# Will this change to a Trainium2 kernel pass its check?

The kernel runs 3 model parts in a row (tinystar, lstm, stablelm) on the 8 cores of one Trainium2 chip. It is written with Tile and Bass and kept as a source tree under src/, which a build step joins into one file. The check builds it, runs it in the instruction-level simulator with the race detector on, and compares the outputs with a reference. The source before the change passes.

## The change

~~~diff
--- a/src/duet.py
+++ b/src/duet.py
@@ -15,8 +15,7 @@
     def hidden(self, s):
         self.keys.turn(s, 20)
     def wait(self, s):
-        for n in (0, 2):
-            heads.fold(s, self.arena, self.sl, n, 4 + n // 2)
+        heads.fold(s, self.arena, self.sl, 0, 4)
     def hand_over(self, s, ready):
         start.turned(s, self.arena, self.c, self.ls, ready)
 class Duet:
@@ -36,10 +35,11 @@
     def second_drive(self, s):
         self.drive(0, range(4), (1,))(s)
     def fold(self, s):
-        heads.fold(s, self.arena, self.sl, 1, 4)
+        for n in (1, 2):
+            heads.fold(s, self.arena, self.sl, n, 3 + n)
     def settle(self, s):
         s.pe.wait(s.dve, s.stated)
-    def pace(self, n, bank=5, cycles=600):
+    def pace(self, n, bank=5, cycles=240):
         def piece(s):
             pace(s, self.arena, bank, self.c.ident[:], self.ls.w_back[:, 0, :], n, cycles)
             s.done(s.pe, self.c.ident)
@@ -88,11 +88,12 @@
     def pieces(self):
         low, high, y0, y1 = (0, 1), (2, 3), list(self.outputs.y0.values()), self.outputs.y1
         return (
-            (self.second_drive, self.pump(3), self.drive(1, (0,)), self.settle, self.drive(1, (1,)), self.pace(3), self.turn(4)),
-            (self.drive(1, high), self.own_inputs, self.pump(2), self.settle, self.drive(2, low), self.own_rows(0), self.first_rows(0), self.turn(2)),
-            (self.pump(2), self.settle, self.drive(2, high), self.pace(2), self.decode.prepare, self.turn(2)),
-            (self.turned, self.own_rows(2), self.qkv(0), self.qkv(1), self.rotate, self.stored(*y0[:2])),
-            (self.own_columns, self.pump(4), self.queries, self.drive(3, low + high), self.scores(0), self.rows(0), self.own_rows(3)),
+            (self.second_drive, self.pump(3), self.settle, self.drive(1, low), self.pace(4), self.turn(4)),
+            (self.drive(1, high), self.own_inputs, self.pump(2), self.settle, self.drive(2, low), self.own_rows(0), self.first_rows(0), self.pace(3),
+             self.decode.prepare, self.turn(4)),
+            (self.pump(2), self.settle, self.drive(2, high), self.pace(5), self.turn(4)),
+            (self.turned, self.own_rows(2), self.qkv(0), self.qkv(1), self.stored(*y0[:2])),
+            (self.own_columns, self.pump(4), self.rotate, self.drive(3, low + high), self.own_rows(3), self.queries, self.scores(0), self.rows(0)),
             (self.pump(4), self.scores(1), self.qkv(2), self.scores(2), self.rows(1), self.weigh(0), self.weigh(1), self.rows(2), self.spread(0),
              self.own_rows(4), self.stored(*y0[2:4])),
             (self.pump(2), self.scores(3), self.mixed(0), self.rows(3), self.spread(1), self.weigh(2), self.mixed(1), self.own_rows(5), self.weigh(3),
@@ -113,7 +114,6 @@
         with Section(lanes, "start_state") as s:
             start.start_state(s, arena, c, ls)
             c.table(s, Act.Exp)
-            self.keys.turn(s, 4)
         for n, (pieces, sends) in enumerate(zip(self.pieces(), self.sends())):
             steps.run(lanes, arena, c, ls, n, self.exchange, pieces, sends, ahead.get(n, {}))
             if n == 2:
--- a/src/lstm/project.py
+++ b/src/lstm/project.py
@@ -12,7 +12,8 @@
         lane.mark(copy(out, src))
     lane.mark(copy(p.natural[:].rearrange("p (b r) -> p r b", r=8), c.ident[0:SEQS, 0:SEQS].rearrange("p (r b) -> p r b", r=8)))
     s.give(p.xown.name, lane)
-    s.done(lane, p.xown, p.natural, c.ident, *p.xt)
+    s.hand(lane, p.xown, p.natural)
+    s.done(lane, c.ident, *p.xt)
 def rows(s, arena, c, p, n, bank, lane):
     nc, i, t = s.lanes.nc, *divmod(n, 2)
     ps = arena.bank(bank)[0:SEQS, 0:P]
--- a/src/stablelm/heads.py
+++ b/src/stablelm/heads.py
@@ -1,7 +1,8 @@
 from src.common import moves, norm
-from src.common.types import P, Alu, Axis
+from src.common.types import Act, P, Alu, Axis
 from src.stablelm.config import BATCH, E, EPS, GROUPS, HEADS, KT, OWN, PER, ROT
 TURNED = (range(0, 5), range(5, 8))
+FOLD_ACT = (1, 3, 6)
 def twice(h):
     return (*TURNED[h], *(8 + k for k in TURNED[h]))
 def statistics(s, p):
@@ -30,14 +31,20 @@
     for k in range(KT):
         last = nc.tensor.matmul(ps, lhsT=p.shift[:, k:k + 1], rhs=w[:, k, :], start=k == 0, stop=k == KT - 1)
         if k % 4 == 3:
-            s.dve.wait(s.pe, s.pe.mark(last))
+            read = s.pe.mark(last)
             for i in range(k - 3, k + 1):
-                s.dve.mark(nc.vector.tensor_scalar(w[:, i, :], w[:, i, :], p.gain[:, i:i + 1], None, Alu.mult))
+                lane, gain = s.act if i % 8 in FOLD_ACT else s.dve, p.gain[:, i:i + 1]
+                lane.wait(s.pe, read)
+                if lane is s.act:
+                    lane.mark(nc.scalar.activation(w[:, i, :], w[:, i, :], Act.Identity, scale=gain))
+                else:
+                    lane.mark(nc.vector.tensor_scalar(w[:, i, :], w[:, i, :], gain, None, Alu.mult))
     s.dve.mark(nc.vector.tensor_copy(p.bias[row, cols], ps))
     s.dve.wait_self()
     s.give(bank, s.dve, s.dve.mark(nc.vector.tensor_tensor(p.bias[64:65, cols], ps, p.bias[row, cols], Alu.subtract)))
     for lane in (s.pe, s.dve):
         s.done(lane, w, arena.pairs[bank // 2])
+    s.done(s.act, w, p.gain)
     s.done(s.pe, p.shift)
     s.done(s.dve, p.gain, p.bias)
 def project(s, arena, c, p, n):
@@ -74,7 +81,7 @@
     s.dve.mark(nc.vector.tensor_tensor(k, q, k, Alu.mult))
     s.dve.wait_self()
     s.dve.mark(nc.vector.tensor_reduce(p.stat[:, 7, :], k.rearrange("p (h e) -> p h e", e=E), axis=Axis.X, op=Alu.add))
-    moves.copy_after(s, s.act, p.qd[:], q, (s.dve, n))
+    s.give("qd", s.act, moves.copy_after(s, s.act, p.qd[:], q, (s.dve, n)))
     s.done(s.dve, p.qkv, p.rot, p.cs, p.stat)
     s.done(s.act, p.qkv, p.qd)
 def regroup(s, p, ps, values, out, picks, rows=slice(0, P)):
@@ -92,7 +99,7 @@
     return k
 def spread(s, arena, c, p, decode):
     ps = arena.bank16(6)[:, 0:2 * P]
-    s.claim(s.pe, 6)
+    s.claim(s.pe, 6, "qd")
     n = moves.turn(s, c, ps, [p.qd[:, t::2] for t in range(2)])
     for h, lane in enumerate((s.dve, s.act, s.dve, s.act)):
         rows = slice(h * PER, (h + 1) * PER)
@@ -101,6 +108,7 @@
         decode.note(s, lane, "queries")
         s.done(lane, p.qx, arena.pairs[3])
     s.claim(s.pe, 7)
+    s.dve.wait_self()
     s.give(7, s.dve, regroup(s, p, arena.bank(7), p.stat[:, 7, :], p.stat[:, 0, :], 0))
     s.done(s.pe, p.qd, c.ident, arena.pairs[3])
 
~~~

## Review

The diff touches heads.fold, the qd copy and spread in src/stablelm/heads.py. This look starts from those hunks: what does the fold claim, wait on and give, and which engine reads w?

~~~text
$ cat -n src/stablelm/heads.py | sed -n '1,80p'
1	from src.common import moves, norm
2	from src.common.types import P, Alu, Axis
3	from src.stablelm.config import BATCH, E, EPS, GROUPS, HEADS, KT, OWN, PER, ROT
4	TURNED = (range(0, 5), range(5, 8))
5	def twice(h):
6	    return (*TURNED[h], *(8 + k for k in TURNED[h]))
7	def statistics(s, p):
8	    norm.finish_stats(s, p, EPS, p.x, norm.beside(p.x[:]))
9	def centre(s, p):
10	    out, x = p.xn[:].rearrange("p (r n) -> p r n", n=P), norm.features(p.x[:])
11	    ready = [norm.centre(s, out[:, 4 * h:4 * h + 4], x[:, 4 * h:4 * h + 4], p) for h in range(2)]
12	    s.done(s.dve, p.mv, p.rstd, p.xn, p.x)
13	    return max(ready)
14	def turned(s, arena, c, p):
15	    for h, lane in enumerate((s.dve, s.act)):
16	        tiles = TURNED[h]
17	        s.claim(s.pe, 6 + h)
18	        n = moves.turn(s, c, arena.bank16(6 + h), [p.xn[:, k * P:(k + 1) * P] for k in tiles])
19	        out = p.ht[:, tiles[0]:tiles[-1] + 1, :].rearrange("p k b -> p (k b)")
20	        moves.copy_after(s, lane, out, arena.bank16(6 + h)[:, 0:len(tiles) * P], (s.pe, n))
21	        s.give(6 + h, lane)
22	        s.give(("ht", h), lane)
23	        s.done(lane, p.ht, arena.pairs[3])
24	    s.done(s.pe, p.xn, c.ident, arena.pairs[3])
25	def fold(s, arena, p, n, bank):
26	    nc, w, cols, row = s.lanes.nc, p.w[n], slice(n * OWN, (n + 1) * OWN), slice(32, 33)
27	    ps = arena.bank(bank)[row, 0:OWN]
28	    s.claim(s.pe, bank)
29	    s.arrived(s.pe, w)
30	    for k in range(KT):
31	        last = nc.tensor.matmul(ps, lhsT=p.shift[:, k:k + 1], rhs=w[:, k, :], start=k == 0, stop=k == KT - 1)
32	        if k % 4 == 3:
33	            s.dve.wait(s.pe, s.pe.mark(last))
34	            for i in range(k - 3, k + 1):
35	                s.dve.mark(nc.vector.tensor_scalar(w[:, i, :], w[:, i, :], p.gain[:, i:i + 1], None, Alu.mult))
36	    s.dve.mark(nc.vector.tensor_copy(p.bias[row, cols], ps))
37	    s.dve.wait_self()
38	    s.give(bank, s.dve, s.dve.mark(nc.vector.tensor_tensor(p.bias[64:65, cols], ps, p.bias[row, cols], Alu.subtract)))
39	    for lane in (s.pe, s.dve):
40	        s.done(lane, w, arena.pairs[bank // 2])
41	    s.done(s.pe, p.shift)
42	    s.done(s.dve, p.gain, p.bias)
43	def project(s, arena, c, p, n):
44	    nc = s.lanes.nc
45	    bank, cols = 6 + n % 2, slice(n * OWN, (n + 1) * OWN)
46	    s.claim(s.pe, bank)
47	    ps = arena.bank(bank)[:, 0:OWN]
48	    for h in range(2):
49	        s.claim(s.pe, ("ht", h))
50	        for k in twice(h):
51	            nc.tensor.matmul(ps, lhsT=p.ht[:, k % 8, :], rhs=p.w[n][:, k, :], start=k == 0, stop=False)
52	    k = s.pe.mark(nc.tensor.matmul(ps, lhsT=c.ones[:, 0:P], rhs=p.bias[:, cols], start=False, stop=True))
53	    s.give(p.w[n].name, s.pe, k)
54	    lane = s.dve if n % 2 else s.act
55	    s.give(bank, lane, moves.copy_after(s, lane, p.qkv[:, cols], ps, (s.pe, k)))
56	    s.give("qkv", lane)
57	    s.hand(s.pe, p.ht)
58	    s.done(s.pe, p.w[n], p.bias, c.ones, arena.pairs[3])
59	    s.done(lane, p.qkv, arena.pairs[3])
60	def rotate(s, p):
61	    nc = s.lanes.nc
62	    x = p.qkv[:, 0:2 * OWN].rearrange("p (h t r) -> p h t r", h=2 * HEADS, r=ROT)[:, :, 0:2, :]
63	    a, b = (p.rot[:, i, :].rearrange("p (h t r) -> p h t r", t=2, r=ROT) for i in range(2))
64	    s.claim(s.dve, "qkv")
65	    s.dve.wait_self()
66	    s.dve.mark(nc.vector.tensor_tensor(a, x, p.cs[:, 0:2, :].unsqueeze(1).to_broadcast([P, 2 * HEADS, 2, ROT]), Alu.mult))
67	    for t in range(2):
68	        one = p.cs[:, 2 + t:3 + t, :].to_broadcast([P, 2 * HEADS, ROT])
69	        s.dve.mark(nc.vector.tensor_tensor(b[:, :, t, :], x[:, :, 1 - t, :], one, Alu.mult))
70	    s.dve.wait_self()
71	    n = s.dve.mark(nc.vector.tensor_tensor(x, a, b, Alu.add))
72	    s.dve.wait_self()
73	    q, k = p.qkv[:, 0:OWN], p.qkv[:, OWN:2 * OWN]
74	    s.dve.mark(nc.vector.tensor_tensor(k, q, k, Alu.mult))
75	    s.dve.wait_self()
76	    s.dve.mark(nc.vector.tensor_reduce(p.stat[:, 7, :], k.rearrange("p (h e) -> p h e", e=E), axis=Axis.X, op=Alu.add))
77	    moves.copy_after(s, s.act, p.qd[:], q, (s.dve, n))
78	    s.done(s.dve, p.qkv, p.rot, p.cs, p.stat)
79	    s.done(s.act, p.qkv, p.qd)
80	def regroup(s, p, ps, values, out, picks, rows=slice(0, P)):
~~~

Lines 14 to 58 show that fold scales w on DVE, while project reads w after claims of a bank and ("ht", h), which DVE gives for h 0 and ACT for h 1. With the diff, ACT scales k 1, 3, 6 modulo 8, so ACT writes read by PE and the gain read by ACT are two open hazards. Lines 60 to 79 show the qd copy. Which helpers in src/duet.py run these?

~~~text
$ cat -n src/duet.py | sed -n '1,80p'
1	from src.common import norm
2	from src.common.order import Section
3	from src.common.types import Act
4	from src.common.warm import pace
5	from src.lstm import cell, project, start, steps
6	from src.lstm.config import FORGET, IN
7	from src.stablelm import attend, heads, load, output
8	class Early:
9	    def __init__(self, lanes, arena, c, ls, sl, keys, ins, vectors):
10	        self.arena, self.c, self.ls, self.sl, self.keys, self.ins, self.lane = arena, c, ls, sl, keys, ins, vectors
11	    def vectors(self, s):
12	        load.small(s, self.ins, self.sl, self.lane)
13	    def columns(self, s):
14	        load.columns(s, self.arena, self.c, self.sl, 4)
15	    def hidden(self, s):
16	        self.keys.turn(s, 20)
17	    def wait(self, s):
18	        for n in (0, 2):
19	            heads.fold(s, self.arena, self.sl, n, 4 + n // 2)
20	    def hand_over(self, s, ready):
21	        start.turned(s, self.arena, self.c, self.ls, ready)
22	class Duet:
23	    def __init__(self, lanes, arena, c, ls, sl, keys, stream, exchange):
24	        self.lanes, self.arena, self.c, self.ls, self.sl, self.stream, self.exchange = lanes, arena, c, ls, sl, stream, exchange
25	        self.keys, self.decode, self.own = keys, attend.Decode(lanes.nc, arena, c, sl), lanes.dma()
26	    def turn(self, n):
27	        return lambda s: self.keys.turn(s, n)
28	    def pump(self, n, behind=False):
29	        def piece(s):
30	            if behind:
31	                s.sp.wait(s.dve, s.dve.n)
32	            self.stream.pump(s, n)
33	        return piece
34	    def drive(self, i, quarters, step=(0, 1)):
35	        return lambda s: cell.drive(s, self.arena, self.ls, i, quarters, step)
36	    def second_drive(self, s):
37	        self.drive(0, range(4), (1,))(s)
38	    def fold(self, s):
39	        heads.fold(s, self.arena, self.sl, 1, 4)
40	    def settle(self, s):
41	        s.pe.wait(s.dve, s.stated)
42	    def pace(self, n, bank=5, cycles=600):
43	        def piece(s):
44	            pace(s, self.arena, bank, self.c.ident[:], self.ls.w_back[:, 0, :], n, cycles)
45	            s.done(s.pe, self.c.ident)
46	        return piece
47	    def stored(self, *tensors):
48	        return lambda s: s.hold(s.dve, s.stated, *tensors)
49	    def own_inputs(self, s):
50	        project.own_columns(s, self.c, self.ls, s.dve)
51	    def own_rows(self, *steps):
52	        def piece(s):
53	            for n in steps:
54	                project.rows(s, self.arena, self.c, self.ls, n, 7, s.act)
55	        return piece
56	    def first_rows(self, n):
57	        return lambda s: project.first_rows(s, self.arena, self.ls, n, 6)
58	    def own_columns(self, s):
59	        load.own_input(s, self.c, self.sl, self.own)
60	    def qkv(self, part):
61	        return lambda s: heads.project(s, self.arena, self.c, self.sl, part)
62	    def rotate(self, s):
63	        heads.rotate(s, self.sl)
64	    def queries(self, s):
65	        heads.spread(s, self.arena, self.c, self.sl, self.decode)
66	    def scores(self, g):
67	        return lambda s: self.decode.scores(s, g)
68	    def rows(self, *groups):
69	        return lambda s: self.decode.rows(s, *groups)
70	    def weigh(self, g):
71	        return lambda s: self.decode.weigh(s, g)
72	    def spread(self, g):
73	        return lambda s: self.decode.spread(s, g)
74	    def mixed(self, g):
75	        return lambda s: self.decode.mix(s, g)
76	    def taken(self, half):
77	        def piece(s):
78	            self.decode.take(s, 2 * half)
79	            self.decode.take(s, 2 * half + 1)
80	            self.decode.new_weights(s, half)
~~~

The diff replaces done by hand, and adds claim and give of qd and a done on ACT for gain. Where are these methods, and arrived, claim and wait, defined in src/?

~~~text
$ grep -rnE 'def (give|claim|hand|done|arrived|wait|wait_self|mark|copy_after|turn|pace)\b|^class ' src
src/duet.py:8:class Early:
src/duet.py:17:    def wait(self, s):
src/duet.py:22:class Duet:
src/duet.py:26:    def turn(self, n):
src/duet.py:42:    def pace(self, n, bank=5, cycles=600):
src/outputs.py:5:class Outputs:
src/tinystar/plan.py:4:class Plan:
src/tinystar/attend.py:9:class Attend:
src/tinystar/attend.py:16:    def claim(self, *banks):
src/tinystar/attend.py:66:    def turn(self, g, unit):
src/common/norm.py:28:def turn(s, c, bank, ps, tiles, ready):
src/common/warm.py:8:def pace(s, arena, bank, lhs, rhs, n, cycles=240):
src/common/moves.py:2:def turn(s, c, out, tiles, rows=slice(0, P)):
src/common/moves.py:12:def copy_after(s, lane, out, in_, *counts):
src/common/arena.py:12:class Region:
src/common/arena.py:23:class Arena:
src/common/stream.py:5:class Load:
src/common/stream.py:11:class Slots:
src/common/stream.py:29:class Stream:
src/common/order.py:1:class Lane:
src/common/order.py:4:    def mark(self, inst, by=1):
src/common/order.py:8:    def wait(self, other, n):
src/common/order.py:12:    def wait_self(self):
src/common/order.py:14:class Lanes:
src/common/order.py:29:class Section:
src/common/order.py:42:    def done(self, lane, *tensors):
src/common/order.py:45:    def hand(self, lane, *tensors, skip=0):
src/common/order.py:55:    def give(self, what, lane, n=None):
src/common/order.py:57:    def claim(self, lane, *what):
src/common/order.py:61:    def arrived(self, lane, tensor):
src/common/consts.py:4:class Consts:
src/common/exchange.py:5:class Exchange:
src/lstm/plan.py:4:class Plan:
src/build.py:43:class Module:
src/stablelm/plan.py:6:class Plan:
src/stablelm/attend.py:6:class Decode:
src/stablelm/keys.py:4:class Keys:
src/stablelm/keys.py:7:    def turn(self, s, n):
~~~

The grep placed claim, give, hand and done in src/common/order.py, lines 42 to 61. The first read of duet showed the helpers but not the list of pieces, which starts at line 88 by the diff. What exactly do claim, done, hand and wait do, and does done on ACT for gain only bookkeep?

~~~text
$ cat -n src/common/order.py | sed -n '1,80p'
1	class Lane:
2	    def __init__(self, engine, sem):
3	        self.engine, self.sem, self.n, self.seen = engine, sem, 0, {}
4	    def mark(self, inst, by=1):
5	        inst.then_inc(self.sem, by)
6	        self.n += by
7	        return self.n
8	    def wait(self, other, n):
9	        if n > self.seen.get(other, 0):
10	            self.engine.wait_ge(other.sem, n)
11	            self.seen[other] = n
12	    def wait_self(self):
13	        self.wait(self, self.n)
14	class Lanes:
15	    def __init__(self, tc, dmas):
16	        nc = tc.nc
17	        self.tc, self.nc = tc, nc
18	        self.spare = [tc.alloc_semaphore(f"dma{i}") for i in range(dmas)]
19	        self.pe = Lane(nc.tensor, tc.alloc_semaphore("lane_pe"))
20	        self.act = Lane(nc.scalar, tc.alloc_semaphore("lane_act"))
21	        self.dve = Lane(nc.vector, tc.alloc_semaphore("lane_dve"))
22	        self.pool = Lane(nc.gpsimd, tc.alloc_semaphore("lane_pool"))
23	        self.sp = Lane(nc.sync, None)
24	        self.dmas = []
25	    def dma(self):
26	        lane = Lane(None, self.spare.pop(0))
27	        self.dmas.append(lane)
28	        return lane
29	class Section:
30	    def __init__(self, lanes, name):
31	        self.lanes, self.name, self.keys, self.credits, self.arrivals = lanes, name, {}, {}, {}
32	        self.ends, self.hands, self.banks = {}, [], {}
33	        self.pe, self.act, self.dve, self.pool, self.sp = lanes.pe, lanes.act, lanes.dve, lanes.pool, lanes.sp
34	    def _all(self):
35	        return [self.pe, self.act, self.dve, self.pool, self.sp, *self.lanes.dmas]
36	    def __enter__(self):
37	        for lane in self._all():
38	            lane.n, lane.seen = 0, {}
39	        self.guard = self.lanes.tc.tile_critical(name=self.name, done=self.keys)
40	        self.guard.__enter__()
41	        return self
42	    def done(self, lane, *tensors):
43	        self.banks.update({(lane, t.name): (lane.n, t) for t in tensors if t.name.startswith("banks")})
44	        self.ends.setdefault(lane, {}).update((t.name, t) for t in tensors if not t.name.startswith("banks"))
45	    def hand(self, lane, *tensors, skip=0):
46	        self.hands.append((lane, lane.n + skip, tensors))
47	    def alone(self, c, lane, *tensors):
48	        self.hand(lane, *tensors)
49	        lane.mark(lane.engine.copy(c.spark[:], c.minus_half[:]) if lane is self.act else lane.engine.engine_nop())
50	    def hold(self, lane, n, *tensors):
51	        self.hands.append((lane, n, tensors))
52	        self.early(self.sp, *tensors)
53	    def early(self, lane, *tensors):
54	        lane.engine.clobber_nop([lane.engine.lower_ap(t[:]) for t in tensors])
55	    def give(self, what, lane, n=None):
56	        self.credits.setdefault(what, []).append((lane, lane.n if n is None else n))
57	    def claim(self, lane, *what):
58	        for one in what:
59	            for other, n in self.credits.pop(one, ()):
60	                lane.wait(other, n)
61	    def arrived(self, lane, tensor):
62	        for dma, n in self.arrivals.get(tensor.name, ()):
63	            lane.wait(dma, n)
64	    def load(self, lane, out, in_, *tensors, engine=None, run=None):
65	        cap = {"max_dma_last_dim": run} if run else {}
66	        n = lane.mark((engine or self.lanes.nc.sync).dma_start(out=out, in_=in_, **cap), 16)
67	        if tensors:
68	            self.done(lane, *tensors)
69	        return n
70	    def __exit__(self, *args):
71	        if args[0] is None:
72	            for (lane, _), (n, bank) in self.banks.items():
73	                self.keys.setdefault((lane.sem, n), []).append(bank[:])
74	            for lane, n, tensors in self.hands:
75	                self.keys.setdefault((lane.sem, min(n, lane.n)), []).extend(t[:] for t in tensors)
76	            for lane in self._all():
77	                if lane.n:
78	                    self.keys.setdefault((lane.sem, lane.n), []).extend(t[:] for t in self.ends.get(lane, {}).values())
79	        return self.guard.__exit__(*args)
~~~

Which pieces run in which order before qkv, and where is the ahead table?

~~~text
$ cat -n src/duet.py | sed -n '81,150p'
81	        return piece
82	    def finished(self, half):
83	        return lambda s: self.decode.finish(s, half)
84	    def ahead(self):
85	        return {0: {FORGET: (self.fold,)}, 2: {FORGET: (self.own_rows(1),), IN: (self.first_rows(1),)}}
86	    def turned(self, s):
87	        heads.turned(s, self.arena, self.c, self.sl)
88	    def pieces(self):
89	        low, high, y0, y1 = (0, 1), (2, 3), list(self.outputs.y0.values()), self.outputs.y1
90	        return (
91	            (self.second_drive, self.pump(3), self.drive(1, (0,)), self.settle, self.drive(1, (1,)), self.pace(3), self.turn(4)),
92	            (self.drive(1, high), self.own_inputs, self.pump(2), self.settle, self.drive(2, low), self.own_rows(0), self.first_rows(0), self.turn(2)),
93	            (self.pump(2), self.settle, self.drive(2, high), self.pace(2), self.decode.prepare, self.turn(2)),
94	            (self.turned, self.own_rows(2), self.qkv(0), self.qkv(1), self.rotate, self.stored(*y0[:2])),
95	            (self.own_columns, self.pump(4), self.queries, self.drive(3, low + high), self.scores(0), self.rows(0), self.own_rows(3)),
96	            (self.pump(4), self.scores(1), self.qkv(2), self.scores(2), self.rows(1), self.weigh(0), self.weigh(1), self.rows(2), self.spread(0),
97	             self.own_rows(4), self.stored(*y0[2:4])),
98	            (self.pump(2), self.scores(3), self.mixed(0), self.rows(3), self.spread(1), self.weigh(2), self.mixed(1), self.own_rows(5), self.weigh(3),
99	             self.spread(2)),
100	            (self.taken(0), self.finished(0), self.mixed(2), self.spread(3), self.own_rows(6), self.mixed(3), self.stored(*y0[4:], *y1[:2])),
101	        )
102	    def sends(self):
103	        ls, sl, out = self.ls, self.sl, self.outputs
104	        first = lambda n, *rows: [lambda: self.exchange.to_first(*(out.rows(ls, i) for i in rows), kept=[out.tokens(ls, n)])]
105	        store = lambda *ns: [lambda: out.store_tokens(*ns)]
106	        behind = (first(0), first(1), [], first(2) + store(0, 1), first(3, 0), first(4) + store(2, 3), first(5, 1),
107	                  store(4, 5) + [lambda i=i: out.store_rows(i) for i in range(2)])
108	        return [([lambda: self.exchange.gather(sl.x[:], ls.first[:])] if n == 2 else [], b) for n, b in enumerate(behind)]
109	    def run(self, outputs):
110	        self.outputs = outputs
111	        lanes, arena, c, ls, sl, ahead = self.lanes, self.arena, self.c, self.ls, self.sl, self.ahead()
112	        start.send_inputs(ls, self.exchange)
113	        with Section(lanes, "start_state") as s:
114	            start.start_state(s, arena, c, ls)
115	            c.table(s, Act.Exp)
116	            self.keys.turn(s, 4)
117	        for n, (pieces, sends) in enumerate(zip(self.pieces(), self.sends())):
118	            steps.run(lanes, arena, c, ls, n, self.exchange, pieces, sends, ahead.get(n, {}))
119	            if n == 2:
120	                with Section(lanes, "statistics") as s:
121	                    heads.statistics(s, sl)
122	                norm.power(lanes, c, sl, self.exchange.cc.last_trigger)
123	                with Section(lanes, "centre") as s:
124	                    heads.centre(s, sl)
125	        with Section(lanes, "mix") as s:
126	            self.taken(1)(s)
127	            self.finished(1)(s)
128	            self.own_rows(7)(s)
129	        for half in range(2):
130	            self.exchange.gather(sl.mixall[half][:].rearrange("p r u b -> p r (u b)"), sl.mixt[half][:].rearrange("p u b -> p (u b)"))
131	        output.run(lanes, arena, sl, 0)
132	        output.run(lanes, arena, sl, 1)
133	        rows = [outputs.rows(ls, i) for i in (2, 3)]
134	        last = [(sl.y2all[half][part], sl.y2[half][part], lambda r, half=half, part=part: sl.y2all[half][part, r, :], range(8))
135	                for half, part in enumerate((slice(0, 64), slice(64, 128)))]
136	        self.exchange.to_first(rows[0], last[0], rows[1], last[1], settle=ls.y0[:])
137	        for i in (2, 3):
138	            outputs.store_rows(i)
139	        for half in range(2):
140	            outputs.store_last(sl.y2all[half], half)
~~~

order.py shows that credits live for one section, that claim waits once on a lane and count, and that done and hand give the tiles a semaphore count at exit. With the diff, pace and the ahead fold of part 2 both use bank 5 in step 0. Where does the step run the ahead fold against the pieces?

~~~text
$ grep -rnE . src/lstm/steps.py
1:from src.common.order import Section
2:from src.lstm import cell
3:def run(lanes, arena, c, p, n, exchange, pieces, sends, ahead):
4:    i, t = divmod(n, 2)
5:    with Section(lanes, f"step{n}") as s:
6:        s.early(s.pe, arena.pairs[i % 2])
7:        s.early(s.act, p.gate, p.prod, arena.pairs[i % 2])
8:        s.early(s.dve, p.gate, p.prod, *p.cell, p.send[t])
9:        state = p.state[n - 1] if n else p.h0t
10:        if n == 0:
11:            for q in cell.ORDER:
12:                cell.back(s, arena, p, 0, 0, q, state)
13:        def add(q):
14:            for piece in ahead.get(q, ()):
15:                piece(s)
16:            if n == 0:
17:                cell.drive(s, arena, p, 0, (q,), (0,))
18:                return s.pe.n
19:            return s.pe.mark(cell.back(s, arena, p, i, t, q, state))
20:        cell.advance(s, arena, p, i, t, add)
21:        s.give(p.w_back.name, s.pe)
22:        s.done(s.pe, p.w_back, state, arena.pairs[i % 2])
23:        s.stated = s.dve.n
24:        s.sp.wait(s.dve, s.stated)
25:        for piece in pieces:
26:            piece(s)
27:    for send in sends[0]:
28:        send()
29:    exchange.gather(p.state[n][:], p.send[t][:])
30:    for send in sends[1]:
31:        send()
~~~

The first grep placed pace at src/common/warm.py line 8, with a default of 240 cycles. Does it claim and give its bank, so that the matmuls cannot land in bank 5 while DVE reads the fold sums?

~~~text
$ cat -n src/common/warm.py | sed -n '1,40p'
1	def warm(s, arena, bank, lhs, rhs, n):
2	    s.claim(s.pe, bank, ("gates", bank // 2))
3	    for _ in range(n):
4	        last = s.lanes.nc.tensor.matmul(arena.bank(bank), lhsT=lhs, rhs=rhs, start=True, stop=True)
5	    if n:
6	        s.pe.mark(last)
7	        s.done(s.pe, arena.pairs[bank // 2])
8	def pace(s, arena, bank, lhs, rhs, n, cycles=240):
9	    for _ in range(n):
10	        s.pe.wait_self()
11	        s.lanes.nc.tensor.nop(cycle_cnt=cycles)
12	        warm(s, arena, bank, lhs, rhs, 1)
~~~

The diff touches the claims of spread and adds a DVE wait_self before regroup. Who writes qx and stat, and what does regroup wait on?

~~~text
$ cat -n src/stablelm/heads.py | sed -n '80,106p'
80	def regroup(s, p, ps, values, out, picks, rows=slice(0, P)):
81	    nc, n = s.lanes.nc, rows.stop - rows.start
82	    spread = p.conv[:, picks, 0:n].rearrange("p (c j) -> p c j", j=PER)
83	    cols = n // PER
84	    first = rows.start // PER
85	    wide = values[:, first:first + cols].unsqueeze(2).to_broadcast([P, cols, PER])
86	    k = s.dve.mark(nc.vector.tensor_tensor(spread, wide, p.place[:].unsqueeze(1).to_broadcast([P, cols, PER]), Alu.mult))
87	    s.pe.wait(s.dve, k)
88	    k = s.pe.mark(nc.tensor.matmul(ps[rows, 0:GROUPS], lhsT=p.conv[:, picks, 0:n], rhs=p.quarter[:], start=True, stop=True))
89	    k = moves.copy_after(s, s.dve, out[rows], ps[rows, 0:GROUPS], (s.pe, k))
90	    s.done(s.pe, p.conv, p.quarter)
91	    s.done(s.dve, p.conv, p.place, p.stat)
92	    return k
93	def spread(s, arena, c, p, decode):
94	    ps = arena.bank16(6)[:, 0:2 * P]
95	    s.claim(s.pe, 6)
96	    n = moves.turn(s, c, ps, [p.qd[:, t::2] for t in range(2)])
97	    for h, lane in enumerate((s.dve, s.act, s.dve, s.act)):
98	        rows = slice(h * PER, (h + 1) * PER)
99	        src = ps[rows].rearrange("p (t b) -> p t b", b=BATCH)
100	        s.give(6, lane, moves.copy_after(s, lane, p.qx[rows, :, h, :], src, (s.pe, n)))
101	        decode.note(s, lane, "queries")
102	        s.done(lane, p.qx, arena.pairs[3])
103	    s.claim(s.pe, 7)
104	    s.give(7, s.dve, regroup(s, p, arena.bank(7), p.stat[:, 7, :], p.stat[:, 0, :], 0))
105	    s.done(s.pe, p.qd, c.ident, arena.pairs[3])
~~~

steps.py runs the ahead fold in add (lines 13 to 20), before the pieces of lines 25 and 26, and warm.py line 2 claims its bank, so pace follows the DVE read of bank 5. In heads.py lines 93 to 105 PE reads qd, and the new claim waits for the ACT copy. Where is the memory of gain, shift, rot and cs?

~~~text
$ grep -rnE '\b(gain|shift|rot|cs|qd|conv|xn)\b.*(=|tile|done|give|hand|claim)|def (columns|small|prepare|own_input|vectors)' src/stablelm
src/stablelm/plan.py:10:        self.gain = const.take("sl_gain", [P, KT], F32)
src/stablelm/plan.py:11:        self.shift = const.take("sl_shift", [P, KT], BF16)
src/stablelm/plan.py:14:        self.cs = const.take("sl_cs", [P, 4, ROT], F32)
src/stablelm/plan.py:35:        self.rot = early.take("sl_rot", [P, 2, 8 * 2 * ROT], F32)
src/stablelm/plan.py:36:        self.qd = early.take("sl_qd", [P, OWN], BF16)
src/stablelm/plan.py:41:        self.xn = arena.region("act", skip=43904).take("sl_xn", [P, HALF], BF16)
src/stablelm/plan.py:47:        self.conv = dead.take("sl_conv", [P, 2, P], F32)
src/stablelm/attend.py:15:    def prepare(self, s):
src/stablelm/load.py:6:def small(s, ins, p, lane):
src/stablelm/load.py:15:def columns(s, arena, c, p, bank):
src/stablelm/load.py:42:def own_input(s, c, p, lane):
src/stablelm/heads.py:10:    out, x = p.xn[:].rearrange("p (r n) -> p r n", n=P), norm.features(p.x[:])
src/stablelm/heads.py:18:        n = moves.turn(s, c, arena.bank16(6 + h), [p.xn[:, k * P:(k + 1) * P] for k in tiles])
src/stablelm/heads.py:31:        last = nc.tensor.matmul(ps, lhsT=p.shift[:, k:k + 1], rhs=w[:, k, :], start=k == 0, stop=k == KT - 1)
src/stablelm/heads.py:63:    a, b = (p.rot[:, i, :].rearrange("p (h t r) -> p h t r", t=2, r=ROT) for i in range(2))
src/stablelm/heads.py:82:    spread = p.conv[:, picks, 0:n].rearrange("p (c j) -> p c j", j=PER)
src/stablelm/heads.py:88:    k = s.pe.mark(nc.tensor.matmul(ps[rows, 0:GROUPS], lhsT=p.conv[:, picks, 0:n], rhs=p.quarter[:], start=True, stop=True))
~~~

The diff moves four key turns from start_state to later sections while the pumps stay where they were. The earlier grep placed pump's class at src/common/stream.py line 29. Does a pump load into a slot whose turns are now emitted after it?

~~~text
$ grep -rnE . src/common/stream.py
1:RING = 10
2:RUN, LONG = 512, 1536
3:def split(out, in_, n):
4:    return [(out[:, i:i + n], in_[:, i:i + n]) for i in range(0, out.shape[1], n)]
5:class Load:
6:    def __init__(self, tensor, *copies, run=None):
7:        self.tensor, self.copies, self.names, self.run = tensor, copies, [tensor.name], run
8:    def over(self, *tensors):
9:        self.names += [t.name for t in tensors]
10:        return self
11:class Slots:
12:    def __init__(self, tensors):
13:        self.tensors, self.put, self.got = tensors, 0, 0
14:    def free(self, s, *tensors):
15:        s.hand(s.pe, *tensors)
16:        for t in tensors:
17:            s.give(t.name, s.pe)
18:    def load(self, view, run=RUN):
19:        self.put += 1
20:        t = self.tensors[(self.put - 1) % len(self.tensors)]
21:        return Load(t, *split(t[:], view, 1 if run == RUN else 2), run=run)
22:    def halves(self, low, high, run=RUN):
23:        load, n = self.load(low), 1 if run == RUN else 2
24:        half = load.tensor.shape[0] // 2
25:        return Load(load.tensor, *split(load.tensor[0:half], low, n), *split(load.tensor[half:], high, n), run=run)
26:    def take(self):
27:        self.got += 1
28:        return self.tensors[(self.got - 1) % len(self.tensors)]
29:class Stream:
30:    def __init__(self, lanes):
31:        self.lanes = lanes
32:        self.rings = [lanes.dma() for i in range(RING)]
33:        self.loads, self.sent = [], 0
34:    def add(self, loads):
35:        self.loads += loads
36:    def pump(self, s, n=1):
37:        for load in self.loads[self.sent:self.sent + n]:
38:            lane = self.rings[self.sent % RING]
39:            s.sp.wait(lane, lane.n)
40:            s.claim(s.sp, *load.names)
(45 lines in all)
~~~

stream.py lines 39 to 40 wait on the ring and claim the slot's names as pump emits a load, so a turn emitted later could lose its slot; plan.py puts rot, qd and conv in the early and dead regions. Which loads go into which slots or over which tiles?

~~~text
$ grep -rnE 'p\.gain|\.over\(|[a-z]\.load\(|\.halves\(|hidden|load\.columns|[sS]lots|\.take\(\)|\.free\(|keys\.turn|Keys\(|stream\.(pump|add)|\.hidden|\.wait\(s\)' src
src/duet.py:14:        load.columns(s, self.arena, self.c, self.sl, 4)
src/duet.py:15:    def hidden(self, s):
src/duet.py:16:        self.keys.turn(s, 20)
src/duet.py:27:        return lambda s: self.keys.turn(s, n)
src/duet.py:32:            self.stream.pump(s, n)
src/duet.py:116:            self.keys.turn(s, 4)
src/tinystar/layers.py:15:            ffn.run(lanes, arena, c, p, l, stream, exchange, (2, 5, 2), beside.hidden, y, beside.wait, beside.hand_over)
src/tinystar/start.py:35:        stream.pump(s, 1)
src/tinystar/start.py:37:        stream.pump(s, 1)
src/tinystar/project.py:72:        stream.pump(s, loads[0])
src/tinystar/project.py:74:        w = p.slots.take()
src/tinystar/project.py:80:        p.slots.free(s, w)
src/tinystar/project.py:81:        stream.pump(s, loads[1])
src/tinystar/plan.py:1:from src.common.stream import Slots
src/tinystar/plan.py:47:        self.slots = Slots([ring.take(f"ts_w{i}", [P, 6, D], BF16) for i in range(7)])
src/tinystar/ffn.py:60:            p.slots.free(s, weights[g - 1])
src/tinystar/ffn.py:76:        w_o = p.slots.take()
src/tinystar/ffn.py:80:        p.slots.free(s, w_o)
src/tinystar/ffn.py:81:        stream.pump(s, loads[0])
src/tinystar/ffn.py:84:    ups, downs = ([p.slots.take() for _ in range(BLOCKS)] for _ in range(2))
src/tinystar/ffn.py:107:        stream.pump(s, loads[1])
src/tinystar/ffn.py:112:        stream.pump(s, loads[2])
src/tinystar/ffn.py:125:        p.slots.free(s, *downs)
src/tinystar/attend.py:135:        stream.pump(s, loads)
src/tinystar/load.py:7:    return s.load(lane, p.tokens[:], view.rearrange("i c d -> i (c d)"), p.tokens)
src/tinystar/load.py:12:    load = lambda out, in_: s.load(lane, out, in_, engine=engine)
src/tinystar/load.py:22:    load = lambda out, in_: s.load(lane, out, in_)
src/tinystar/load.py:50:    loads = [p.slots.load(view("tinystar_w_q")), p.slots.halves(w_o[0], w_o[1], run)]
src/tinystar/load.py:51:    return loads + [p.slots.load(up[:, :, b * D:(b + 1) * D], run) for b in range(BLOCKS)] + [p.slots.load(down[b], run) for b in range(BLOCKS)]
src/schedule.py:24:    slots = ts.slots.tensors
src/schedule.py:26:        load.over(sl.keys[i])
src/schedule.py:29:            load.over(slots[slot])
src/schedule.py:33:            load.over(slots[slot])
src/schedule.py:45:    stream.add(all_loads(ins, c, ts, ls, sl))
src/schedule.py:46:    keys, vectors = Keys(sl), [lanes.dma() for _ in range(2)]
src/common/stream.py:11:class Slots:
src/common/stream.py:23:        load, n = self.load(low), 1 if run == RUN else 2
src/common/stream.py:42:                s.load(lane, out, in_, run=load.run)
src/common/consts.py:34:        return s.load(self.loaded, self.core[:], self.count[:, bass.ds(self.pid, 1)], self.core, self.count)
src/stablelm/load.py:9:        s.load(lane, p.rows[n * KT:(n + 1) * KT, :], ins[name].rearrange("(r p) -> r p", p=P), engine=act)
(47 lines in all)
~~~

The grep shows in src/schedule.py line 26 that loads go over sl.keys[i] and lines 29 and 33 over slots; it did not show how turn frees keys, nor a writer of gain. Which loads lie over which keys and in which place of the stream, so that the later turns in duet.py can be set against the pumps of 3, 2, 2 and 4?

~~~text
$ cat -n src/schedule.py | sed -n '1,75p'
1	from src.common.arena import Arena
2	from src.common.consts import Consts
3	from src.common.exchange import Exchange
4	from src.common.order import Lanes
5	from src.common.stream import RING, Stream, split
6	from src.duet import Duet, Early
7	from src.outputs import Outputs
8	from src.lstm import load as lstm_load
9	from src.lstm.config import STEPS
10	from src.lstm.plan import Plan as LstmPlan
11	from src.stablelm import load as stablelm_load
12	from src.stablelm.keys import Keys
13	from src.stablelm.plan import Plan as StablelmPlan
14	from src.tinystar import layers as tinystar
15	from src.tinystar import load as tinystar_load
16	from src.tinystar.plan import Plan as TinystarPlan
17	SENDS = 2 + 2 * 2 + 2 + STEPS + 6 + 1 + STEPS // 2 + 2 + 2 + 1
18	DMAS = RING + 5
19	def all_loads(ins, c, ts, ls, sl):
20	    first, second = tinystar_load.loads(ins, ts, 0), tinystar_load.loads(ins, ts, 1)
21	    keys = stablelm_load.cache(sl.raw, ins["stablelm_k_past"], lambda out, src: split(out, src, 4))
22	    values = stablelm_load.cache(sl.values, ins["stablelm_v_past"], lambda out, src: split(out, src, 4))
23	    w_q, w_k, w_v, w_o = stablelm_load.weights(ins, sl)
24	    slots = ts.slots.tensors
25	    for i, load in enumerate(values[12:]):
26	        load.over(sl.keys[i])
27	    for i, slot in ((0, 5), (2, 2), (4, 3), (6, 4)):
28	        for load in values[i:i + 2]:
29	            load.over(slots[slot])
30	    w_back, w_in, h0a, h0b, c0, b_in, b_out, w_own = lstm_load.loads(ins, c, ls)
31	    for slot, loads in ((0, w_q), (1, w_k), (6, (c0, *w_v))):
32	        for load in loads:
33	            load.over(slots[slot])
34	    return [*first, *second[:3], w_back, w_in, h0a, h0b, b_in, b_out, w_own, *second[3:], c0, *values[:2], *keys[:12], *w_q, *keys[12:15], *w_v, *w_k,
35	            keys[15], *values[2:8], *values[10:12], *w_o, *values[8:10], *values[12:]]
36	def run(tc, ins, outs):
37	    nc = tc.nc
38	    arena, lanes = Arena(nc), Lanes(tc, DMAS)
39	    ts, ls, sl = TinystarPlan(arena), LstmPlan(arena), StablelmPlan(arena)
40	    stream = Stream(lanes)
41	    def first(s, c):
42	        tinystar_load.first(s, ins, c, ts, lanes.dma())
43	    c = Consts(lanes, arena, first, (*ts.rows, ls.b_out, sl.bias))
44	    outputs = Outputs(nc, outs, c.pid)
45	    stream.add(all_loads(ins, c, ts, ls, sl))
46	    keys, vectors = Keys(sl), [lanes.dma() for _ in range(2)]
47	    buffers = [*(t[:] for t in (*ts.kvall, *ts.htx, ts.partx, *ls.xt, *ls.state, sl.x, *sl.mixall, *sl.y2all)), *outputs.buffers()]
48	    with Exchange(tc, SENDS, buffers) as exchange:
49	        tinystar.run(lanes, arena, c, ts, stream, exchange, ins, vectors, ls.y0, Early(lanes, arena, c, ls, sl, keys, ins, vectors[1]))
50	        Duet(lanes, arena, c, ls, sl, keys, stream, exchange).run(outputs)
~~~

src/schedule.py lines 34 to 35 put the values that lie over sl.keys last in the stream; they do not show the number of raw slots, so that part stays weighed. The writer of gain and the body of prepare were also not read and stay open.

## Verdict

1. The diff splits the weight scaling between DVE and ACT, moves fold, prepare, rotate and key turns, shortens pace, and hands xown over earlier.
2. Fold: ACT waits for the PE mark of the matmuls that read w (the diff), and done on ACT names w. project reads w in steps 3 and 5 (duet.py 94 and 96), later Sections than the fold of step 0 (duet.py 85), so the keys of order.py 74 to 78 carry the ordering, likely enforced by Tile. The order of gain before ACT was not read: open, likely covered through PE.
3. Bank 5: the fold runs ahead of the pieces (steps.py 13 to 26) and gives bank 5; pace claims it (warm.py 2).
4. rotate and spread now share step 4, where Tile orders nothing inside the Section. PE read of qd after the ACT copy is guarded by give and claim of "qd"; the DVE read of stat by wait_self before regroup. This is the heaviest risk and it is closed.
5. Keys: turns remain 20, 4, 4, 4 against 20, 4, 4, 2, 2, so 32. Values over keys come last (schedule.py 35). The raw slot count was not read: open, likely safe.
6. prepare one step earlier, and rotate behind the pump of 4 with rot in the early region (plan.py 35): overlap not read, open, weighed as likely safe.
7. own_columns: hand takes the count after its last marked copy, so it covers the writes.

Forecast: passes.

## The check

~~~text
tile_stack_tinystar_lstm_stablelm.py: 35 modules, 1793 lines
Relative error of output 0 in the simulator: 4.566e-03
Relative error of output 1 in the simulator: 4.889e-03
Relative error of output 2 in the simulator: 5.982e-03
1 passed
~~~

## What the pass rests on

The check passed; it does not show which of the open hazards were near. Under the pieces of the changed duet.py, own_rows(3) stands between rotate and queries. Does project.rows make PE wait for an ACT count later than the qd copy, which would hide the loss of the qd claim?

~~~text
$ cat -n src/lstm/project.py | sed -n '1,50p'
1	import concourse.bass as bass
2	from src.common import moves
3	from src.common.norm import beside, features
4	from src.common.types import P
5	from src.lstm.config import AHEAD, FT, KT, PER, SEQS
6	FIRST = (slice(0, SEQS), slice(SEQS, P))
7	def own_columns(s, c, p, lane):
8	    copy = s.lanes.nc.scalar.copy if lane is s.act else s.lanes.nc.vector.tensor_copy
9	    for i, n in enumerate(AHEAD):
10	        src = p.xt[i][:].rearrange("p r (n f b) -> p n f r b", f=FT, b=PER)[:, :, bass.ds(c.pid % FT, 1)]
11	        out = p.xown[:, i:i + n, :].rearrange("p n (f r b) -> p n f r b", f=1, r=8)
12	        lane.mark(copy(out, src))
13	    lane.mark(copy(p.natural[:].rearrange("p (b r) -> p r b", r=8), c.ident[0:SEQS, 0:SEQS].rearrange("p (r b) -> p r b", r=8)))
14	    s.give(p.xown.name, lane)
15	    s.hand(lane, p.xown, p.natural)
16	    s.done(lane, c.ident, *p.xt)
17	def rows(s, arena, c, p, n, bank, lane):
18	    nc, i, t = s.lanes.nc, *divmod(n, 2)
19	    ps = arena.bank(bank)[0:SEQS, 0:P]
20	    s.claim(s.pe, bank, p.xown.name)
21	    for k in range(KT):
22	        nc.tensor.matmul(ps, lhsT=p.state[n][:, k, :], rhs=p.w_own[:, k, :], start=k == 0, stop=False)
23	    nc.tensor.matmul(ps, lhsT=p.xown[:, n, :], rhs=c.ident[:], start=False, stop=False)
24	    k = s.pe.mark(nc.tensor.matmul(ps, lhsT=c.ones[:, 0:SEQS], rhs=p.b_out[:], start=False, stop=True))
25	    s.done(s.pe, p.w_own, p.state[n], p.xown, p.b_out, c.ident, c.ones, arena.pairs[bank // 2])
26	    k = moves.copy_after(s, lane, p.y1[i][:, t, :], ps, (s.pe, k))
27	    s.give(bank, lane, k)
28	    s.give(("rows", n), lane, k)
29	    s.hand(lane, p.y1[i])
30	    s.done(lane, arena.pairs[bank // 2])
31	def first_rows(s, arena, p, n, bank):
32	    nc, part = s.lanes.nc, FIRST[n]
33	    ps = arena.bank(bank)[part, 0:P]
34	    s.claim(s.pe, bank, ("rows", n))
35	    n = s.pe.mark(nc.tensor.matmul(ps, lhsT=p.natural[:, 0:part.stop - part.start], rhs=p.y1[0][:, n, :], start=True, stop=True))
36	    out = p.first[part, :]
37	    s.give(bank, s.dve, moves.copy_after(s, s.dve, features(out), ps, (s.pe, n)))
38	    s.dve.wait_self()
39	    s.dve.mark(nc.vector.bn_stats(beside(out), features(out)))
40	    s.hand(s.pe, p.y1[0])
41	    s.done(s.pe, p.natural, arena.pairs[bank // 2])
42	    s.hand(s.dve, p.first)
43	    s.done(s.dve, arena.pairs[bank // 2])
~~~

In the changed order drive also stands between rotate and queries. Does drive in src/lstm/cell.py make PE claim or wait on ACT?

~~~text
$ grep -rnE 'def |claim|wait|give|mark' src/lstm/cell.py
4:def gate(arena, i, t, q):
7:def inner(q):
9:def fold(s, p):
11:    s.dve.mark(s.lanes.nc.vector.tensor_tensor(both, both, p.w_in[:, FT:KT, :], Alu.add))
13:def drive(s, arena, p, i, quarters, steps=(0, 1)):
15:    s.claim(s.pe, ("gates", i % 2))
22:    s.pe.mark(last)
24:def back(s, arena, p, i, t, q, state):
29:def advance(s, arena, p, i, t, add):
36:            s.pe.wait(s.act, read[over[q]])
37:        s.act.wait(s.pe, add(q))
38:        read[q] = s.act.mark(nc.scalar.activation(p.gate[:, q, :], gate(arena, i, t, q), Act.Tanh, bias=p.b_gate[:, q:q + 1], scale=inner(q)))
40:            s.dve.wait(s.act, read[FORGET])
41:            s.dve.mark(nc.vector.scalar_tensor_tensor(p.prod[:, 1, :], p.gate[:, FORGET, :], 1.0, old[:], Alu.add, Alu.mult))
43:            s.dve.wait(s.act, read[q])
44:            s.dve.mark(nc.vector.scalar_tensor_tensor(p.prod[:, 0, :], p.gate[:, IN, :], 1.0, p.gate[:, q, :], Alu.add, Alu.mult))
45:            s.dve.wait_self()
46:            summed = s.dve.mark(nc.vector.tensor_tensor(p.prod[:, 1, :], p.prod[:, 0, :], p.prod[:, 1, :], Alu.add))
47:    s.give(("gates", i % 2), s.act)
49:    s.act.wait(s.dve, summed)
50:    n = s.act.mark(nc.scalar.activation(p.prod[:, 0, :], p.prod[:, 1, :], Act.Tanh, scale=0.5))
51:    s.dve.wait(s.act, read[OUT])
52:    s.dve.mark(nc.vector.tensor_scalar(p.gate[:, OUT, :], p.gate[:, OUT, :], 0.5, 0.5, Alu.mult, Alu.add))
53:    s.dve.wait_self()
54:    s.dve.mark(nc.vector.tensor_scalar(new[:], p.prod[:, 1, :], 0.5, None, Alu.mult))
55:    s.dve.wait(s.act, n)
58:    s.dve.mark(nc.vector.tensor_tensor(p.send[t][:], p.gate[:, OUT, :], p.prod[:, 0, :], Alu.mult))
~~~

project.py line 20 shows that own_rows(3) claims bank 7 and xown, not a later ACT count, and cell.py line 15 makes drive(3) claim ("gates", 1), while advance in step 4 gives ("gates", 0) at line 47, before the pieces. Neither covers the qd copy. Does the check then fail once spread no longer claims "qd"?

In step 4 the changed kernel runs rotate and spread in one Section. ACT copies the queries into sl_qd, and PE turns that tile in spread. The claim of "qd" makes PE wait for the ACT mark of the copy. Without it, PE's claims between the two, gates in drive and bank 7 and xown in rows, do not reach that mark. Tile likely adds no order inside a Section, so the race detector should report the PE read of sl_qd against the ACT write, whatever the time at which PE arrives.

~~~diff
--- a/src/stablelm/heads.py
+++ b/src/stablelm/heads.py
@@ -99,7 +99,7 @@
     return k
 def spread(s, arena, c, p, decode):
     ps = arena.bank16(6)[:, 0:2 * P]
-    s.claim(s.pe, 6, "qd")
+    s.claim(s.pe, 6)
     n = moves.turn(s, c, ps, [p.qd[:, t::2] for t in range(2)])
     for h, lane in enumerate((s.dve, s.act, s.dve, s.act)):
         rows = slice(h * PER, (h + 1) * PER)
~~~

The build should succeed and the simulator should stop with a data race, likely a RaceCondition on sl_qd between the ACT copy of rotate and a PE transpose of spread in step 4.

~~~text
tile_stack_tinystar_lstm_stablelm.py: 35 modules, 1793 lines
E   concourse.bass_interp.WorkerRaceCondition: Worker process crashed during simulation: 1 (exit code 1), 2 (exit code 1), 3 (exit code 1), 4 (exit code 1), 5 (exit code 1), 6 (exit code 1), 7 (exit code 1), 8 (exit code 1)
E   Worker 1 raised bass_rust.RaceCondition: Single-core race (core 0)
E   READ(timed_kernel/sl_qd_248) without proper synchronization with prior op WRITE(timed_kernel/sl_qd_248) which is Activation instruction #220, but this READ is only synchronized with Activation instructions through #216.
E   Prior Instruction I-3832 : ACT TensorCopy wait:S[lane_dve]>=253 out=[dt.bfloat16@timed_kernel/sl_qd_248_set:[[256, 128], [1, 256]]] in=[dt.float32@timed_kernel/sl_qkv_246_set:[[768, 128], [1, 256]]]  update:S[lane_act]++1 layer=timed_kernel
E   Current Instruction I-3893 :  PE Matmult out=[dt.bfloat16@banks67_set:[[2048, 128], [1, 128]]] in=[dt.bfloat16@timed_kernel/ident_270_set:[[128, 128], [1, 128]], dt.bfloat16@timed_kernel/sl_qd_248_set:[[256, 128], [2, 128]]] start_tensor_calc=True stop_tensor_calc=True is_transpose=True tile_size=(128, 128) tile_position=(0, 0)  layer=timed_kernel
E   Prior WRITE AP: PhysicalAccessPattern(ap=[[256, 128], [1, 256]], offset=0, dtype=dt.bfloat16, dynamic_ap_info=None, memref='timed_kernel/sl_qd_248', memsetref='timed_kernel/sl_qd_248_set', shape_register=None, bass_ap=None)
E   Current READ AP: PhysicalAccessPattern(ap=[[256, 128], [2, 128]], offset=0, dtype=dt.bfloat16, dynamic_ap_info=None, memref='timed_kernel/sl_qd_248', memsetref='timed_kernel/sl_qd_248_set', shape_register=None, bass_ap=None)
E   Shadow view of prior WRITE:1407
E   Shadow view of current READ:1410
E   Prior Instruction Traceback:
E     File "test_sim_stack_tinystar_lstm_stablelm.py", line 1161, in test_tile_stack_tinystar_lstm_stablelm
E       _rtest()
E     File "test_sim_stack_tinystar_lstm_stablelm.py", line 867, in test_tile_stack_tinystar_lstm_stablelm
E       _ret = tile_stack_tinystar_lstm_stablelm_kernel(tc, ins, outs)
E     File "src/main.py:10, in tile_stack_tinystar_lstm_stablelm_kernel
E       schedule__run(tc, ins, outs)
E     File "src/schedule.py:50, in schedule__run
E       duet__Duet(lanes, arena, c, ls, sl, keys, stream, exchange).run(outputs)
E     File "src/duet.py:118, in run
E       lstm_steps__run(lanes, arena, c, ls, n, self.exchange, pieces, sends, ahead.get(n, {}))
E     File "src/lstm/steps.py:26, in lstm_steps__run
E       piece(s)
E     File "src/duet.py:63, in rotate
E       stablelm_heads__rotate(s, self.sl)
E     File "src/stablelm/heads.py:84, in stablelm_heads__rotate
E       s.give("qd", s.act, common_moves__copy_after(s, s.act, p.qd[:], q, (s.dve, n)))
E     File "src/common/moves.py:15, in common_moves__copy_after
E       return common_moves__copy(s, lane, out, in_)
E     File "src/common/moves.py:11, in common_moves__copy
E       return lane.mark((nc.scalar.copy if lane is s.act else nc.vector.tensor_copy)(out, in_))
E   Current Instruction Traceback:
E     File "test_sim_stack_tinystar_lstm_stablelm.py", line 1161, in test_tile_stack_tinystar_lstm_stablelm
E       _rtest()
E     File "test_sim_stack_tinystar_lstm_stablelm.py", line 867, in test_tile_stack_tinystar_lstm_stablelm
E       _ret = tile_stack_tinystar_lstm_stablelm_kernel(tc, ins, outs)
E     File "src/main.py:10, in tile_stack_tinystar_lstm_stablelm_kernel
E       schedule__run(tc, ins, outs)
E     File "src/schedule.py:50, in schedule__run
E       duet__Duet(lanes, arena, c, ls, sl, keys, stream, exchange).run(outputs)
E     File "src/duet.py:118, in run
...
E     File "src/common/moves.py:6, in common_moves__turn
E       last = s.lanes.nc.tensor.transpose(out[0:cols, at:at + n], t, c.ident[rows, rows])
E   caused by RuntimeError: in instruction I-3893: OpDebugInfo(OpDebugInfoData { op_name: None, tensorizer_id: None, filename: Some("tile_stack_tinystar_lstm_stablelm.py"), lineno: Some(285), bass_funcname: Some("common_moves__turn"), kernel_name: Some("test_tile_stack_tinystar_lstm_stablelm:timed_kernel"), 
E   (The other workers' errors are in this exception's `raised`, and on stderr.)
1 failed
~~~

## Why

The change moves rotate in src/duet.py from step 3 to step 4, so the ACT copy into sl_qd and the PE transposes of spread fall into one Section, a tile_critical body (order.py 39). Tile adds no waits between the instructions of such a body (02-tile.md). In src/stablelm/heads.py rotate gives "qd" with the copy's lane_act count and spread claims it on PE. With only that claim removed, the run ended in a RaceCondition on sl_qd: the read was synchronized with ACT through #216, the write was #220. The runs do not isolate the split fold, the moved turns and prepare, the hand of xown or the DVE wait before regroup.

With copy and read of sl_qd in one Section, the kernel failed without the claim and passed with it; the source before passed without it, the copy one step earlier.

Read before the verdict: src/stablelm/heads.py:1-80, src/duet.py:1-80, src/common/order.py:1-80, src/duet.py:81-150, src/common/warm.py:1-40, src/stablelm/heads.py:80-106, src/schedule.py:1-75.
